# Will this change to a Trainium2 kernel pass its check?

The kernel runs 3 model parts in a row (dinov, qwen, clip) on the 8 cores of one Trainium2 chip. It is written with Tile and Bass and kept as a source tree under src/, which a build step joins into one file. The check builds it, runs it in the instruction-level simulator with the race detector on, and compares the outputs with a reference. The source before the change passes.

## The change

~~~diff
--- a/src/clip/norm.py
+++ b/src/clip/norm.py
@@ -3,23 +3,20 @@
 from src.common.basics import ACTF, ALU, P
 from src.common.norm import by_feature, by_token, centre, feature_sums, mean_plus_eps, rsqrt, RSQRT_SCALE
 from src.common.planner import act, Cost, dve, mm
-from src.clip.config import DIM, early, EPS, GROUP, MT, parts_of, tile_groups
+from src.clip.config import DIM, early, EPS, GROUP, LAYERS, MT, parts_of, tile_groups
 from src.clip.constants import TABLE_OF
 def sums(k, values, no):
     ps = k.bank("t", f32(P, no))
     feature_sums(k.nc, k.ones[:], ps[:], values)
     return ps
-def layer_norm(k, ch, l, which):
+def layer_norm(k, ch, l, which, xb):
     nc, no = k.nc, ch.own
     cols, ln = MT * no, early(ch, l, "ln")
     scratch = lambda name, kind: k.scratch(ln, name, kind)
     x = k.t[f"x_{ch.name}"]
     gain, bias = k.vector(("g_a", "g_m")[which], l), k.vector(("b_a", "b_m")[which], l)
-    yield Cost(("act", act(cols)), join=True, take={ln: 1}, rank=1)
-    xb = scratch("ln_x", bf16(P, MT, no))
-    nc.scalar.copy(xb[:], x[:])
-    yield Cost(("pe", 0.4), chain=True, take={"t": 1}, rank=1)
-    ps = sums(k, xb, no)
+    yield Cost(("pe", 0.4), needs=[xb[1]], take={"t": 1}, rank=1)
+    ps = sums(k, xb[0], no)
     yield Cost(("dve", dve(cols * 1.2)), chain=True, give=("t",), rank=1)
     c = scratch("ln_c", f32(P, MT, no))
     centre(nc, c[:], ps[:], x[:], DIM)
@@ -44,7 +41,7 @@
     yield Cost(("pool", 0.1 + MT * ch.own / 500), join=True, rank=4, needs=[("cols", TABLE_OF[name])])
     x = k.t[f"x_{ch.name}"]
     by_feature(k.nc.gpsimd, x[:], x[:], k.vector(name, l), ALU.add)
-def reduce_partials(k, ch, l, which, rounded=False):
+def reduce_partials(k, ch, l, which):
     nc, cols = k.nc, MT * ch.own
     stored = [("stored", which, l, ch.name, at) for at, _ in tile_groups(ch.n)]
     yield Cost(("pe", mm(cols) + 0.16), take={"t": 1}, needs=stored, rank=1)
@@ -52,18 +49,22 @@
     ps = k.bank("t", f32(P, MT, ch.own))
     own = part[:, bass.ds(k.rank_pe, 1), :, :].rearrange("p o m t -> p (o m) t")
     nc.tensor.matmul(ps[:], k.ident[:], own, start=True, stop=False, skip_group_check=True)
-    parts, out = parts_of(ch, which), x
-    for i, (m0, m1) in enumerate(parts):
+    for i, (m0, m1) in enumerate(parts_of(ch, which)):
         needs = [("pd" if which == "m" else "po", l, ch.name, i)]
         yield Cost(("pe", mm((m1 - m0) * ch.own, GROUP - 1) + 0.1), needs=needs, rank=1)
         for j in range(GROUP - 1):
             nc.tensor.matmul(
                 ps[:, m0:m1], k.ident[:], recv[:, j, m0:m1], start=False, stop=j == GROUP - 2, skip_group_check=True
             )
-    take = {"x_out": 1} if rounded else {}
-    yield Cost(("dve", dve(cols, 0.155)), chain=True, take=take, give=("t",), rank=1)
-    if rounded:
-        out = k.scratch("x_out", "x_out", bf16(P, MT, ch.own))
-    nc.vector.tensor_tensor(out[:], x[:], ps[:], op=ALU.add)
-    return out
+    last = which == "m" and l + 1 == LAYERS
+    resource, name = ("x_out", "x_out") if last else (early(ch, l + (which == "m"), "ln"), "ln_x")
+    event, took = ("rounded", which, l, ch.name), ("dve", dve(cols, 0.155))
+    yield Cost(took, chain=True, take={resource: 1}, give=("t",) if last else (), rank=1, sets=event)
+    xb = k.scratch(resource, name, bf16(P, MT, ch.own))
+    nc.vector.tensor_tensor(xb[:], x[:], ps[:], op=ALU.add)
+    if last:
+        return xb
+    yield Cost(took, give=("t",), rank=1)
+    nc.vector.tensor_tensor(x[:], x[:], ps[:], op=ALU.add)
+    return xb, event
 
--- a/src/clip/stages.py
+++ b/src/clip/stages.py
@@ -52,8 +52,8 @@
     attend(k, ch, l)
     yield Cost(join=True, sets=("attended", l, name), rank=0)
     yield from project_out(k, ch, l)
-    yield from reduce_partials(k, ch, l, "a")
-    yield from layer_norm(k, ch, l, 1)
+    rounded = yield from reduce_partials(k, ch, l, "a")
+    yield from layer_norm(k, ch, l, 1, rounded)
     yield send_cost(("hm", l, name), ch, RINGS)
     all_gather(k, ch, l, "m")
     yield from add_bias(k, ch, l, "b_down")
@@ -87,14 +87,14 @@
         k.plan.later(LATER[name][2 * l])
         yield from ffn_up(k, ch, l, ("hm", l, name))
         yield from ffn_down(k, ch, l)
-        done = yield from reduce_partials(k, ch, l, "m", rounded=l + 1 == LAYERS)
+        rounded = yield from reduce_partials(k, ch, l, "m")
         if l + 1 < LAYERS:
-            yield from layer_norm(k, ch, l + 1, 0)
+            yield from layer_norm(k, ch, l + 1, 0, rounded)
             yield send_cost(("ha", l + 1, name), ch, RINGS)
             all_gather(k, ch, l + 1, "a")
             yield from add_bias(k, ch, l + 1, "b_o")
             yield Cost(("pool", 0.0), needs=[("ha", l + 1, name)])
-    yield from finish(k, ch, done)
+    yield from finish(k, ch, rounded)
 def clip_input(program):
     segment = program.arena.segment("clip.x_in")
     rows = [segment.tile(bf16(P, DIM), name=f"rows_{ch.name}") for ch in CHUNKS]
--- a/src/common/planner.py
+++ b/src/common/planner.py
@@ -67,7 +67,7 @@
         self.marks = []
         self.mark = None
         self.now = 0.0
-        self.log = None
+        self.log = []
         self.fill, self.filled = None, None
         self.after = {}
         self._free = {}
@@ -167,4 +167,5 @@
             self.provide(c.more, t)
             self._finish(s)
         self._threads = None
+        open("plan.txt", "w").write("\n".join(f"{a:.2f} {t:.2f} {n} {c.ops} sets={c.sets} take={c.take} needs={c.needs}" for a, t, n, c in self.log))
 
--- a/src/qwen/plan.py
+++ b/src/qwen/plan.py
@@ -20,8 +20,8 @@
 BESIDE = (
     _BESIDE | {
         3: "h2a r3 h1b", 4: "h2b h3 hs", 7.5: "kv", 8: "bk q0", 8.5: "sk", 9: "b0", 9.5: "q1 p0", 10: "b1 vc",
-        10.5: "p1", 11.5: "vt s0 m0 e0", 15: "t2 c2 z3", 15.5: "t3 c3", 16.5: "av", 17: "o0 o1", 19: "a0 n1a",
-        20: "a1 n1b", 22: "n2a n2b n3 g0 g1",
+        10.5: "p1", 11.5: "vt s0 m0 e0", 15: "t2 c2 z3", 15.5: "t3 c3 av", 16: "o0 o1", 18: "a0 n1a", 19: "a1 n1b",
+        21: "n2a n2b n3 g0 g1",
     },
     _BESIDE | {
         2.5: "h2a r3 h1b", 3.5: "h2b h3 hs", 7: "kv", 7.5: "bk q0", 8: "sk", 8.5: "b0", 9: "q1 p0", 10: "b1 vc",
~~~

## Review

The diff reworks layer_norm and reduce_partials so that a bf16 copy of x is written from PSUM and x is updated afterwards. This look reads src/clip/norm.py, the first file of the diff. Which scratch tiles and resources does layer_norm take and give, and which later step reads x?

~~~text
$ cat -n src/clip/norm.py | sed -n '1,72p'
1	from concourse import bass
2	from src.common.arena import bf16, f32
3	from src.common.basics import ACTF, ALU, P
4	from src.common.norm import by_feature, by_token, centre, feature_sums, mean_plus_eps, rsqrt, RSQRT_SCALE
5	from src.common.planner import act, Cost, dve, mm
6	from src.clip.config import DIM, early, EPS, GROUP, MT, parts_of, tile_groups
7	from src.clip.constants import TABLE_OF
8	def sums(k, values, no):
9	    ps = k.bank("t", f32(P, no))
10	    feature_sums(k.nc, k.ones[:], ps[:], values)
11	    return ps
12	def layer_norm(k, ch, l, which):
13	    nc, no = k.nc, ch.own
14	    cols, ln = MT * no, early(ch, l, "ln")
15	    scratch = lambda name, kind: k.scratch(ln, name, kind)
16	    x = k.t[f"x_{ch.name}"]
17	    gain, bias = k.vector(("g_a", "g_m")[which], l), k.vector(("b_a", "b_m")[which], l)
18	    yield Cost(("act", act(cols)), join=True, take={ln: 1}, rank=1)
19	    xb = scratch("ln_x", bf16(P, MT, no))
20	    nc.scalar.copy(xb[:], x[:])
21	    yield Cost(("pe", 0.4), chain=True, take={"t": 1}, rank=1)
22	    ps = sums(k, xb, no)
23	    yield Cost(("dve", dve(cols * 1.2)), chain=True, give=("t",), rank=1)
24	    c = scratch("ln_c", f32(P, MT, no))
25	    centre(nc, c[:], ps[:], x[:], DIM)
26	    cg = scratch("ln_cg", f32(P, MT, no))
27	    k.plan.fork((Cost(("pool", 0.2 + cols / 480), rank=1), lambda: by_feature(nc.gpsimd, cg[:], c[:], gain, ALU.mult)))
28	    yield Cost(("act", act(cols)), chain=True, rank=1)
29	    sq = scratch("ln_sq", bf16(P, MT, no))
30	    nc.scalar.activation(sq[:], c[:], ACTF.Square)
31	    yield Cost(("pe", 0.4), chain=True, take={"t": 1}, rank=1)
32	    ps = sums(k, sq, no)
33	    yield Cost(("dve", 8 * dve(no, 0.187)), chain=True, give=("t",), rank=1)
34	    var = scratch("ln_var", f32(P, no))
35	    mean_plus_eps(nc, var[:], ps[:], DIM, EPS)
36	    rstd = rsqrt(nc, var[:], lambda name: scratch(f"rs_{name}", f32(P, no))[:])
37	    sets = {"sets": ("normed", l, ch.name)} if which else {}
38	    yield Cost(("dve", 2 * dve(cols * 1.1, 0.145)), join=True, give=(ln,), rank=1, **sets)
39	    by_token(nc, cg[:], cg[:], rstd, RSQRT_SCALE)
40	    k.exchange.settle(kind=("h", ch.name))
41	    own = k.landing("h", ch, l, "am"[which])[:, bass.ds(k.rank_dve, 1), :, :].rearrange("p o m t -> p (o m) t")
42	    k.plan.mark = by_feature(nc.vector, own, cg[:], bias, ALU.add)
43	def add_bias(k, ch, l, name):
44	    yield Cost(("pool", 0.1 + MT * ch.own / 500), join=True, rank=4, needs=[("cols", TABLE_OF[name])])
45	    x = k.t[f"x_{ch.name}"]
46	    by_feature(k.nc.gpsimd, x[:], x[:], k.vector(name, l), ALU.add)
47	def reduce_partials(k, ch, l, which, rounded=False):
48	    nc, cols = k.nc, MT * ch.own
49	    stored = [("stored", which, l, ch.name, at) for at, _ in tile_groups(ch.n)]
50	    yield Cost(("pe", mm(cols) + 0.16), take={"t": 1}, needs=stored, rank=1)
51	    x, part, recv = k.t[f"x_{ch.name}"], k.t[f"part_{ch.name}"], k.landing("recv", ch, l, which)
52	    ps = k.bank("t", f32(P, MT, ch.own))
53	    own = part[:, bass.ds(k.rank_pe, 1), :, :].rearrange("p o m t -> p (o m) t")
54	    nc.tensor.matmul(ps[:], k.ident[:], own, start=True, stop=False, skip_group_check=True)
55	    parts, out = parts_of(ch, which), x
56	    for i, (m0, m1) in enumerate(parts):
57	        needs = [("pd" if which == "m" else "po", l, ch.name, i)]
58	        yield Cost(("pe", mm((m1 - m0) * ch.own, GROUP - 1) + 0.1), needs=needs, rank=1)
59	        for j in range(GROUP - 1):
60	            nc.tensor.matmul(
61	                ps[:, m0:m1], k.ident[:], recv[:, j, m0:m1], start=False, stop=j == GROUP - 2, skip_group_check=True
62	            )
63	    take = {"x_out": 1} if rounded else {}
64	    yield Cost(("dve", dve(cols, 0.155)), chain=True, take=take, give=("t",), rank=1)
65	    if rounded:
66	        out = k.scratch("x_out", "x_out", bf16(P, MT, ch.own))
67	    nc.vector.tensor_tensor(out[:], x[:], ps[:], op=ALU.add)
68	    return out
~~~

layer_norm takes the resource ln for its scratch at line 18 and gives it back at line 38; bank t is taken and given at lines 21, 23, 31, 33, 50, 64; centre reads x at line 25. The diff gives no chain on its second add. This look reads src/common/planner.py, named in the diff. What do chain, join, needs, take and give mean?

~~~text
$ cat -n src/common/planner.py | sed -n '1,80p'
1	import math
2	class Steps:
3	    def __init__(self, *named):
4	        self.named = {name: step for steps in named for name, step in steps.items()}
5	    def run(self, names):
6	        for name in names.split():
7	            self.named[name]()
8	    def at(self, plan, i):
9	        self.run(plan.get(i, ""))
10	def merge(*plans):
11	    out = {}
12	    for plan in plans:
13	        for i, names in plan.items():
14	            out[i] = f"{out.get(i, '')} {names}".strip()
15	    return out
16	def run_all(thread):
17	    for _ in thread:
18	        pass
19	class Cost:
20	    def __init__(
21	        self, *ops, chain=False, join=False, eager=False, take=None, give=(), hold=None, needs=(), sets=None,
22	        lag=0.0, more=None, rank=5,
23	    ):
24	        self.ops, self.chain, self.join, self.eager = ops, chain, join, eager
25	        self.take, self.give, self.hold = take or {}, give, hold
26	        self.needs, self.sets, self.lag, self.more, self.rank = needs, sets, lag, more or {}, rank
27	def mm(n, count=1):
28	    return count * (n / 2000 + 0.0025)
29	def act(n, fixed=0.17):
30	    return fixed + 0.00083 * n
31	def dve(n, fixed=0.09):
32	    return fixed + 0.00104 * n
33	class ArrayClock:
34	    WINDOW, LOW, HIGH, SLOW = 3.4, 1.3, 2.4, 1.65
35	    def __init__(self):
36	        self.busy, self.end, self.warm = self.WINDOW, 0.0, True
37	    def run(self, start, cost):
38	        self.busy *= math.exp(-(start - self.end) / self.WINDOW)
39	        self.warm = self.warm and self.busy >= self.LOW
40	        took = cost if self.warm else cost * self.SLOW
41	        left = math.exp(-took / self.WINDOW)
42	        self.busy = round(self.busy * left + self.WINDOW * (1 - left), 9)
43	        self.warm = self.warm or self.busy > self.HIGH
44	        self.end = start + took
45	        return took
46	class Thread:
47	    def __init__(self, name, gen, priority, start=0.0, parent=None):
48	        self.name, self.gen, self.priority, self.parent = name, gen, priority, parent
49	        self.ready = self.done = start
50	        self.joined = start
51	        self.held = {}
52	        self.forks = 0
53	        self.later = parent.later if parent else 0
54	        self.cost = next(gen, None)
55	NEVER = 1e9
56	HOP = 0.08
57	SLACK = 0.2
58	IDLE, FREE, FILL = 0.7, 0.4, 512 / 2000
59	def _one_by_one(steps):
60	    for cost, emit in steps:
61	        cost.chain = True
62	        yield cost
63	        emit()
64	class Plan:
65	    def __init__(self):
66	        self.events = {}
67	        self.marks = []
68	        self.mark = None
69	        self.now = 0.0
70	        self.log = None
71	        self.fill, self.filled = None, None
72	        self.after = {}
73	        self._free = {}
74	        self._threads = self._running = None
75	        self._end = 0.0
76	    def provide(self, resources, at=0.0):
77	        for name, which in resources.items():
78	            self._free.setdefault(name, []).extend([at, one] for one in which)
79	    def held(self, name, i=0):
80	        return self._running.held[name][i][1]
~~~

This look reads the second half of the file src/common/planner.py, which the diff also patches near line 167: how does the planner choose the next step, book engine time and release events, and what does it do when no step can go?

~~~text
$ cat -n src/common/planner.py | sed -n '81,160p'
81	    def later(self, by):
82	        if self._running:
83	            self._running.later = by
84	    def fork(self, *steps, hands=None):
85	        gen = steps[0] if len(steps) == 1 and hasattr(steps[0], "send") else _one_by_one(steps)
86	        if self._threads is None:
87	            return run_all(gen)
88	        parent = self._running
89	        child = Thread(parent.name, gen, parent.priority, self._end, parent)
90	        if hands is None and not hasattr(steps[0], "send"):
91	            hands = {name: len(parent.held.get(name, ())) for cost, _ in steps for name in cost.give}
92	        for name, count in (hands or {}).items():
93	            mine = parent.held.get(name, [])
94	            child.held[name], parent.held[name] = mine[:count], mine[count:]
95	        parent.forks += 1
96	        self._threads.append(child)
97	    def _start(self, s, clock):
98	        c = s.cost
99	        if c is None or c.join and s.forks:
100	            return NEVER
101	        needs = [*c.needs, *(event for name in c.take for event in self.after.get(name, ()))]
102	        if any(e not in self.events for e in needs):
103	            return NEVER
104	        if any(len(self._free[name]) < n for name, n in c.take.items()):
105	            return NEVER
106	        after = max(s.done, s.joined) + HOP if c.join else s.done + HOP if c.chain else s.ready
107	        at = s.ready if c.eager else max([after, *(self.events[e] for e in needs)])
108	        if not c.eager and c.ops:
109	            at = max(at, clock[c.ops[0][0]])
110	        return max([at, *(sorted(self._free[name])[n - 1][0] for name, n in c.take.items())])
111	    def _finish(self, s):
112	        while s.parent and s.cost is None and not s.forks:
113	            assert not any(s.held.values()), f"{s.name} keeps {s.held}"
114	            self._threads.remove(s)
115	            s.parent.forks -= 1
116	            s.parent.joined = max(s.parent.joined, s.done, s.joined)
117	            s = s.parent
118	    def interleave(self, gens):
119	        clock, array = dict.fromkeys(("pe", "act", "dve", "pool", "dma", "ring"), 0.0), ArrayClock()
120	        self._threads = [Thread(n, g, i) for i, (n, g) in enumerate(gens)]
121	        def fill_gap(at, end):
122	            spare = [which for free, which in sorted(self._free[self.filled]) if free <= at]
123	            n = 0
124	            while spare and at + FILL * (1 if array.warm else array.SLOW) <= end:
125	                at, n = at + array.run(at, FILL), n + 1
126	            if n:
127	                self.fill(n, spare[0])
128	        while True:
129	            starts = ((self._start(s, clock), s) for s in self._threads)
130	            options = [(at, s.cost.rank + s.later, s.priority, s) for at, s in starts if at < NEVER]
131	            if not options:
132	                stuck = [(s.name, s.cost.needs, s.cost.take, s.forks) for s in self._threads if s.cost is not None]
133	                assert not stuck, (stuck, self._free)
134	                break
135	            first = min(o[0] for o in options)
136	            at, _, _, s = min((o for o in options if o[0] <= first + SLACK), key=lambda o: (o[1], o[0], o[2]))
137	            c, t, held = s.cost, at, NEVER
138	            if c.eager:
139	                t = max([s.done + HOP, *(self.events[e] for e in c.needs)])
140	            for i, (engine, cost) in enumerate(c.ops):
141	                t = max(t + (HOP if i else 0), clock[engine])
142	                if engine == "pe":
143	                    if self.fill and t - clock["pe"] > IDLE:
144	                        fill_gap(clock["pe"], t - FREE)
145	                    t += array.run(t, cost)
146	                else:
147	                    t += cost
148	                clock[engine] = t
149	                if i == (len(c.ops) - 1 if c.hold is None else c.hold):
150	                    held = t
151	            for name, n in c.take.items():
152	                cells = sorted(self._free[name])[:n]
153	                self._free[name] = [x for x in self._free[name] if x not in cells]
154	                s.held[name] = s.held.get(name, []) + cells
155	            s.ready = s.ready if c.eager else at
156	            s.done = max(s.done, t)
157	            self.now, self._end, self._running = at, t, s
158	            if c.sets:
159	                self.events[c.sets] = t + c.lag
160	            if self.log is not None:
~~~

A step with chain starts after the previous one is done, join waits for forks, a taken resource must be free at line 104, self.after adds needs, and a stuck plan fails the assertion at line 133. The printed lines stopped at 160. This look reads the tail of src/common/planner.py: what does the log hold, which the new write unpacks, and which held cell does give release?

~~~text
$ cat -n src/common/planner.py | sed -n '158,172p'
158	            if c.sets:
159	                self.events[c.sets] = t + c.lag
160	            if self.log is not None:
161	                self.log.append((at, t, s.name, c))
162	            self.marks.append((t, None))
163	            s.cost = next(s.gen, None)
164	            self.marks[-1] = (t, self.mark)
165	            for name in c.give:
166	                self._free[name] += [[held, which] for _, which in s.held.pop(name)]
167	            self.provide(c.more, t)
168	            self._finish(s)
169	        self._threads = None
~~~

The diff takes the resource named by early, x_out, and bank t, and places them with k.scratch and k.bank. Where over src/ are early, x_out, ln_x, scratch, provide and after defined or set, so that the memory behind each resource can be followed?

~~~text
$ grep -rnE 'early\(|x_out|ln_x|def scratch|def bank|\.provide\(|\.after\b|layer_norm\(|LN_|reduce_partials\(' src
src/qwen/stages.py:102:    k.plan.provide({"th": range(2)})
src/common/arena.py:127:    def banks(self, name, held=False):
src/common/arena.py:129:    def bank(self, bank, kind, name):
src/common/planner.py:72:        self.after = {}
src/common/planner.py:101:        needs = [*c.needs, *(event for name in c.take for event in self.after.get(name, ()))]
src/common/planner.py:167:            self.provide(c.more, t)
src/clip/stages.py:55:    yield from reduce_partials(k, ch, l, "a")
src/clip/stages.py:56:    yield from layer_norm(k, ch, l, 1)
src/clip/stages.py:90:        done = yield from reduce_partials(k, ch, l, "m", rounded=l + 1 == LAYERS)
src/clip/stages.py:92:            yield from layer_norm(k, ch, l + 1, 0)
src/clip/stages.py:138:def banks_of_before(k):
src/clip/stages.py:146:    k.plan.provide(BANKS)
src/clip/first.py:18:    nc, n, fn = k.nc, ch.n, early(ch, 0, "fn")
src/clip/norm.py:12:def layer_norm(k, ch, l, which):
src/clip/norm.py:14:    cols, ln = MT * no, early(ch, l, "ln")
src/clip/norm.py:19:    xb = scratch("ln_x", bf16(P, MT, no))
src/clip/norm.py:47:def reduce_partials(k, ch, l, which, rounded=False):
src/clip/norm.py:63:    take = {"x_out": 1} if rounded else {}
src/clip/norm.py:66:        out = k.scratch("x_out", "x_out", bf16(P, MT, ch.own))
src/clip/config.py:50:                self.plan.provide({resource: range(count)})
src/clip/config.py:53:        self.plan.after.update(AFTER)
src/clip/config.py:54:    def scratch(self, resource, name, kind, i=0):
src/clip/config.py:57:    def bank(self, resource, kind, i=0):
src/clip/config.py:59:def early(ch, l, resource):
src/clip/config.py:72:    "ln_c": (0, 1280), "ln_cg": (0, 1280), "ln_x": (0, 640), "ln_sq": (0, 640), "ln_var": (0, 128),
src/clip/config.py:82:            "ln_c": (3, 1280), "ln_cg": (1, 1280), "ln_x": (1, 640), "ln_sq": (1, 640), "ln_var": (2, 128),
src/clip/config.py:87:        "x_out": (3, {"x_out": (6, 640)}),
src/clip/output.py:24:    yield Cost(("pe", mm(P, 10)), ("act", act(640)), join=True, take={"t": 2}, give=("t", "x_out"), rank=1)
src/clip/attention.py:41:    res = lambda name: early(ch, l, name)
src/clip/attention.py:83:    res = lambda name: early(ch, l, name)
~~~

The log holds four-tuples, which the new write unpacks, and give pops the thread's whole list of that resource after the step's instructions are emitted. The list pointed to src/clip/config.py lines 50 to 87 for early, scratch and the placement of ln_x and x_out. This look reads there: which memory, which names, how many cells and which after events stand behind each?

~~~text
$ cat -n src/clip/config.py | sed -n '38,112p'
38	        where = {0: "early_keep", 1: f"b_{slot}" if slot else "b_keep"}.get(ch.index, "keep")
39	        return self.tile(f"{name}_{ch.name}", kind, where, slot and f"{slot}_{ch.name}")
40	    def landing(self, what, ch, l, which):
41	        early = ch is CHUNKS[0] and (what, l, which) in (("h", 0, "m"), ("recv", 0, "a"))
42	        return self.t[f"{what}_{ch.name}{'0' if early else ''}"]
43	    def reserve(self):
44	        for slot, (first, each) in KEEP.items():
45	            self.segment("keep").reserve(slot, each, 1, first)
46	        self._home = {}
47	        for segment, table in SCRATCH.items():
48	            for resource, (count, tiles) in table.items():
49	                self._home[resource] = segment
50	                self.plan.provide({resource: range(count)})
51	                for name, (first, each) in tiles.items():
52	                    self.segment(segment).reserve(f"{resource}.{name}", each, count, first)
53	        self.plan.after.update(AFTER)
54	    def scratch(self, resource, name, kind, i=0):
55	        segment = self.segment(self._home[resource])
56	        return segment.tile_at(f"{resource}.{name}", self.plan.held(resource, i), kind, name)
57	    def bank(self, resource, kind, i=0):
58	        return self.arena.bank(self.plan.held(resource, i), kind, f"ps_{resource}")
59	def early(ch, l, resource):
60	    name = f"{resource}{ch.index}"
61	    return name if l == 0 and any(name in table for table in SCRATCH.values()) else resource
62	def tile_groups(n, count=MT):
63	    size = 4 if n == P else 5
64	    return [(at, min(size, count - at)) for at in range(0, count, size)]
65	def parts_of(ch, which):
66	    if which == "a":
67	        return ((0, MT),)
68	    return ((0, 8), (8, MT)) if ch.n == P else ((0, 5), (5, MT))
69	KEEP = {"part_c": (1, 1280), "hid_c": (1, 2560), "x_c": (1, 640)}
70	_FN = {"fn_stats": (0, 96), "fn_mv": (0, 32), "fn_var": (0, 32), "fn_r": (0, 32)}
71	_LN = {
72	    "ln_c": (0, 1280), "ln_cg": (0, 1280), "ln_x": (0, 640), "ln_sq": (0, 640), "ln_var": (0, 128),
73	    "rs_y": (0, 128), "rs_r": (0, 128), "rs_p": (0, 128),
74	}
75	SCRATCH = {
76	    "temp": {
77	        "smask": (4, {"smask": (2, 2560)}),
78	        "probs": (5, {"probs": (5, 1280)}),
79	        "pt": (2, {"pt": (0, 2048)}),
80	        "z": (2, {"tanh": (4, 2048), "up_z": (4, 2048)}),
81	        "ln": (2, {
82	            "ln_c": (3, 1280), "ln_cg": (1, 1280), "ln_x": (1, 640), "ln_sq": (1, 640), "ln_var": (2, 128),
83	            "rs_y": (2, 128), "rs_r": (2, 128), "rs_p": (2, 128),
84	        }),
85	        "fn": (2, {name: (7, each) for name, (_, each) in _FN.items()}),
86	        "rowmax": (6, {"rowmax": (7, 32)}),
87	        "x_out": (3, {"x_out": (6, 640)}),
88	    },
89	    "early": {
90	        "smask0": (2, {"smask": (0, 1024)}),
91	        "probs0": (5, {"probs": (0, 512)}),
92	        "pt0": (2, {"pt": (0, 1024)}),
93	        "ln0": (1, _LN),
94	        "fn0": (1, _FN),
95	        "rowmax0": (3, {"rowmax": (0, 32)}),
96	    },
97	    "b_keep": {"fn1": (1, _FN)},
98	    "b_early": {
99	        "smask1": (2, {"smask": (0, 2048)}),
100	        "probs1": (3, {"probs": (0, 1024)}),
101	        "pt1": (1, {"pt": (1, 2048)}),
102	        "rowmax1": (3, {"rowmax": (0, 32)}),
103	    },
104	    "b_ln": {"ln1": (1, _LN)},
105	    "c_early": {"probs2": (2, {"probs": (0, 1280)})},
106	}
107	AFTER = dict.fromkeys(("smask1", "probs1", "rowmax1"), [("normed", 0, "a")]) | {
108	    "z": [("step", 41)], "fn": [("step", 41)], "ln": [("rows_read",)], "probs2": [("attended", 0, "b")],
109	    "probs": [("normed", 0, "b"), ("attended", 0, "c")],
110	}
~~~

ln has 2 cells that every chunk shares after layer 0, with rows_read as an after event; ln0 and ln1 have 1 cell each; x_out has 3 cells. Open hazards so far: t held while ln is awaited (planner cycle), cells of ln_x reused, x overwritten while read, and the qwen schedule moved. This look reads src/clip/stages.py: where does it provide BANKS, and what else runs there?

~~~text
$ cat -n src/clip/stages.py | sed -n '80,158p'
80	            k.exchange.settle(before.first_sent)
81	            make_attention_tiles(k, [ch])
82	        yield from start_stream(k, ch)
83	    for l in range(LAYERS):
84	        if l:
85	            k.plan.later(LATER[name][2 * l - 1])
86	            yield from attention_stream(k, ch, l)
87	        k.plan.later(LATER[name][2 * l])
88	        yield from ffn_up(k, ch, l, ("hm", l, name))
89	        yield from ffn_down(k, ch, l)
90	        done = yield from reduce_partials(k, ch, l, "m", rounded=l + 1 == LAYERS)
91	        if l + 1 < LAYERS:
92	            yield from layer_norm(k, ch, l + 1, 0)
93	            yield send_cost(("ha", l + 1, name), ch, RINGS)
94	            all_gather(k, ch, l + 1, "a")
95	            yield from add_bias(k, ch, l + 1, "b_o")
96	            yield Cost(("pool", 0.0), needs=[("ha", l + 1, name)])
97	    yield from finish(k, ch, done)
98	def clip_input(program):
99	    segment = program.arena.segment("clip.x_in")
100	    rows = [segment.tile(bf16(P, DIM), name=f"rows_{ch.name}") for ch in CHUNKS]
101	    cores = lambda die: [GROUP * die + r for r in range(GROUP)]
102	    block = lambda ch, j: rows[ch.index][BLK * j : BLK * (j + 1), :]
103	    wanted = [
104	        (ch.row0 + BLK * (2 * j + die), block(ch, j), cores(die))
105	        for ch in CHUNKS for j in range(ch.n // BLK) for die in range(DIES)
106	    ]
107	    return HandOver(program.exchange, wanted, rows)
108	def clip_loads(k):
109	    k.w = make_weights(k)
110	    return load_list(k)
111	def prepare_clip(k):
112	    nc = k.nc
113	    k.tile("mask_run", f32(P, 512 + P), "loads")
114	    load_first_gains(k, nc.sync)
115	    for table in (1, 0, 2):
116	        load_vectors(k, table, nc.sync)
117	    load_masks(k)
118	    make_constants(k)
119	def make_early_tiles(k):
120	    for ch, segment in zip(CHUNKS, ("early_land", "b_land")):
121	        make_landing(k, [ch], [0], segment)
122	    ch = CHUNKS[0]
123	    k.tile(f"recv_{ch.name}0", bf16(P, GROUP - 1, MT, ch.own), "early_land")
124	    k.tile(f"h_{ch.name}0", bf16(P, GROUP, MT, ch.own), "early_land")
125	    return early_landing(k), EARLY_KINDS
126	def start_attention(k):
127	    k.rank_pe = k.nc.tensor.snap(k.program.pid_pe % GROUP)
128	    make_attention_tiles(k, CHUNKS[:1])
129	def layer_before(k, before, thread, handed):
130	    for cost in thread:
131	        k.plan.mark = before.last_matmul
132	        yield cost
133	    a, b, _ = (ch.name for ch in CHUNKS)
134	    needs = [("arrived",), ("hm", 0, a), ("k", 0, b), ("v", 0, b)]
135	    yield Cost(("pool", 0.4), needs=needs, sets=("open",), rank=0)
136	    make_stream_tiles(k)
137	    open_exchanges(k, before.rows_left)
138	def banks_of_before(k):
139	    yield Cost(take={"mlp": len(BANKS["mlp"])}, needs=[("step", 41)], more=MORE_BANKS, rank=0)
140	    k.plan.fill = lambda n, bank: k.constants.warm_pe(n, k.arena.bank(bank, f32(P, 512), "warm")[:])
141	    k.plan.filled = "mm"
142	def run_clip(k, handed, before, thread):
143	    for ch in CHUNKS:
144	        k.t[f"rows_{ch.name}"] = handed.tiles[ch.index][0 : ch.n, :]
145	    k.reserve()
146	    k.plan.provide(BANKS)
147	    k.plan.events.update(PLANNED)
148	    chunks = [(ch.name, chunk_stream(k, ch, handed, before)) for ch in CHUNKS]
149	    threads = [
150	        ("q", layer_before(k, before, thread, handed)), ("w", weight_stream(k)), *chunks, ("v", spread_rest(k)),
151	        ("s", store_rows(k, before)), ("m", banks_of_before(k)),
152	    ]
153	    k.plan.interleave(threads)
154	    k.exchange.close()
~~~

The lines showed that run_clip provides BANKS at 146 and that the step at 139 in banks_of_before hands over MORE_BANKS, without the counts. Open hazards: t against ln in the planner, the reuse of ln_x, the early qwen steps. Where over src/ are BANKS, MORE_BANKS, LATER, rows_read, CHUNKS and BESIDE set?

~~~text
$ grep -rnE 'BANKS\b|^LATER|rows_read|^CHUNKS|BESIDE|def finish|\"x_|x_\{|def tile_at|def reserve|fork\(|^LAYERS|^ *(, )?LAYERS' src
src/qwen/stages.py:12:    BESIDE, DOWN_GROUPS, FIRST, FIRST_B, FIRST_LOADS, LAST, LAST_COLUMNS, LAST_GROUPS, LOADS, REDUCES, ROW_TILES, ROWS_BEFORE,
src/qwen/stages.py:76:    plan = merge(BESIDE[0], LOADS[1], REDUCES, ROWS_BEFORE[0])
src/qwen/stages.py:78:    plan, p = merge(BESIDE[1], LOADS[2], LAST_COLUMNS, third, ROWS_BEFORE[1]), passes[1, 0]
src/qwen/stages.py:112:            k.plan.fork((rows_cost(m1 - m0), lambda m0=m0, m1=m1: a.rows(m0, m1)))
src/qwen/stages.py:133:        "a": lambda: k.plan.fork(rows_of_a()),
src/qwen/stages.py:137:        steps |= {f"{'ABC'[b.i]}{i}": lambda b=b, i=i: k.plan.fork(rows_of_b(b, i)) for i in range(len(groups))}
src/qwen/config.py:7:LAYERS = 2
src/qwen/gate.py:34:    def finish_gate(self):
src/qwen/gate.py:44:    def finish_up(self):
src/qwen/gate.py:91:    def finish_gate(self):
src/qwen/gate.py:97:    def finish_up(self):
src/qwen/plan.py:19:_BESIDE = {-0.5: "r2 h1a", 12: "s1 m1 z0 e1", 13: "t0 c0 s2 m2 z1 e2", 14: "t1 c1 s3 m3 z2 e3"}
src/qwen/plan.py:20:BESIDE = (
src/qwen/plan.py:21:    _BESIDE | {
src/qwen/plan.py:26:    _BESIDE | {
src/qwen/steps.py:86:                k.plan.fork((cost, t.finish_gate), hands={"mlp": 1})
src/qwen/steps.py:90:                k.plan.fork((cost, t.finish_up), hands={"mlp": 1, "th": 1})
src/qwen/steps.py:107:                k.plan.fork((cost, t.store), hands={"mlp": 1})
src/qwen/steps.py:115:                k.plan.fork((Cost(("pool", 0.1), needs=needs, rank=0, sets=("sent", d.base + m), lag=lag), send))
src/schedule.py:13:BESIDE_DOWN = {2: "N"} | {i: "L" for i in range(4, 12)}
src/schedule.py:14:BESIDE_THIRD_MLP = {i: "L2" for i in (14, 15, 16, 17, 19)} | {20: "N"}
src/schedule.py:15:BESIDE_LAST_MLP = {3: "M T", 4: "L2", 4.5: "L2"}
src/schedule.py:27:        down_and_rows(dinov, Steps(steps), BESIDE_DOWN)
src/schedule.py:31:        first_mlps(qwen, steps, BESIDE_THIRD_MLP)
src/schedule.py:35:        run_clip(clip, rows, qwen, last_mlp(qwen, rows, landing, kinds, steps, BESIDE_LAST_MLP))
src/common/basics.py:11:PSUM_BANKS = 8
src/common/arena.py:1:from src.common.basics import BANK_BYTES, BF16, F32, I32, PSUM_BANKS
src/common/arena.py:2:from src.common.memory import BANKS, BUFS, check, SEGMENTS
src/common/arena.py:33:    def reserve(self, tag, each, bufs, first=0):
src/common/arena.py:36:    def tile_at(self, tag, which, kind, name):
src/common/arena.py:64:        self._free = list(range(PSUM_BANKS))
src/common/arena.py:128:        return (HeldBanks if held else BankSet)(self, BANKS[name])
src/common/arena.py:131:        assert 0 <= bank and bank + n <= PSUM_BANKS, name
src/common/memory.py:12:    "x_in": [(139744, 162400)],
src/common/memory.py:23:    "x_in": [(169504, 175648)],
src/common/memory.py:56:    "x_in": [(104032, 111712)],
src/common/memory.py:83:BANKS = {
src/common/memory.py:92:_BESIDE = "clip: x_in w_att loads tables early_land early_keep b_land"
src/common/memory.py:101:    "qwen, last MLP": f"{_MLP} send1 send2 recv1 recv2 {_BESIDE} early",
src/common/memory.py:102:    "qwen, last rows": f"{_LAST} send2 recv2 {_BESIDE} w_up b_keep b_part b_hid b_early",
(99 lines in all)
~~~

The list was cut at 40 lines, so BANKS of clip, LATER, CHUNKS and rows_read remain without a printed setting; BESIDE is merged in src/qwen/stages.py lines 76 and 78. The diff moves av, o0, o1, a0 and n2a earlier in its first table. This look reads src/qwen/stages.py from there: which neighbours in the plan do these steps have?

~~~text
$ cat -n src/qwen/stages.py | sed -n '22,101p'
22	    return HandOver(program.exchange, wanted, [rows])
23	def start_qwen(k, handed, rows_before):
24	    k.rows_before = rows_before
25	    k.xrow = [handed.tiles[0][:, x, :] for x in range(2)]
26	    k.obuf = [k.nc.dram_tensor(f"obuf{x}", [OWN, 7 * D], BF16).ap() for x in range(2)]
27	    k.rope, k.work1, k.work, k.small = (k.segment(name) for name in ("rope", "work1", "work", "small"))
28	    k.banks = k.arena.banks("qwen.held", held=True)
29	    both = lambda segment, name, kind: [k.segment(segment).tile(kind, name=f"{name}{x}") for x in range(2)]
30	    k.xt = both("state", "xt", f32(P, KT, OWN))
31	    k.qt = both("att", "qt", bf16(P, HCOLS + 8))
32	    k.yrecv = both("att", "yrecv", bf16(P, OCOLS))
33	    k.hall = [k.segment(f"landing_{'ab'[x]}").tile(bf16(P, N_CORES, OCOLS), name=f"hall{x}") for x in range(2)]
34	    k.make(
35	        "att", hp=bf16(P, 2, 2, KT, OWN), kv=bf16(P, 2, 4, 2, PAIR), vb=bf16(P, 2 * CHUNK),
36	        vt=bf16(P, 5, P), mix=bf16(P, HCOLS), ysend=bf16(P, OCOLS),
37	    )
38	    k.make("first_h", h_first=bf16(P, 2, 2, KT, OWN))
39	    k.make("norm", hs=bf16(P, KT, OWN), late=f32(P, OWN), late_all=f32(P, N_CORES, OWN))
40	    k.make("landing_last", recv=bf16(P, N_CORES, OCOLS))
41	    k.exchange.settle()
42	    handed.arrived("x")
43	    also = [ap for part in rows_before for ap in part.landing]
44	    landing = [k.kv, k.hp, *k.yrecv, *k.hall, k.late_all, k.recv, *also]
45	    k.exchange.open(landing, kinds=20, reads=7)
46	    for x in range(2):
47	        k.nc.vector.memset(k.qt[x][:], 0.0)
48	def first_attention(k, keep_rows):
49	    named = {
50	        "O": lambda: k.load_next(FIRST_LOADS), "K": keep_rows,
51	        "CA": lambda: make_rope_tables(k, 0), "CB": lambda: make_rope_tables(k, 1),
52	        "V0": lambda: spread_vectors(k, 0), "V1": lambda: spread_vectors(k, 1), "MK": lambda: make_masks(k),
53	    }
54	    named |= {f"W{n}": lambda n=n: warm_up(k, n) for n in range(1, 10)}
55	    att = [FirstAttention(k, x) for x in range(2)]
56	    for x, prefix in enumerate("AB"):
57	        norm = (Norm if x else LateNorm)(k, x, "g_m", 0, k.hs[:], f"m0{x}")
58	        k.b_steps = steps_of(att[x], norm)
59	        named |= {f"{prefix}.{name}": step for name, step in k.b_steps.items()}
60	    Steps(named).run(FIRST)
61	def first_mlps(k, named, third):
62	    def beside(layer, x, attention):
63	        reduces = {f"R{i}": (lambda i=i: reduce_down(passes[layer, x], 4 * i, 4 * i + 4)) for i in range(2)}
64	        return attention | {"wl": lambda: join_last_columns(k, layer), "L": k.load_next} | reduces
65	    def second_attention(x):
66	        return steps_of(Attention(k, 1, x), Norm(k, x, "g_m", 1, k.hs[:], f"m1{x}"), passes[0, x])
67	    rows = k.rows_steps = rows_steps(k)
68	    k.make("send", send=bf16(P, N_CORES, OCOLS))
69	    k.banks.start_mlps()
70	    k.make("hid", hid=bf16(P, FT, CHUNK))
71	    order = ((0, 0), (0, 1), (1, 0))
72	    passes = {(layer, x): Pass(k, layer, x, WHOLE, k.hid, k.send, k.recv) for layer, x in order}
73	    plan = merge(FIRST_B, LOADS[0], REDUCES, LAST_COLUMNS)
74	    down = [(passes[0, 0], DOWN_GROUPS)]
75	    run_all(mlp(passes[0, 0], beside(0, 0, k.b_steps), plan, down, sections=((4, 8),), ahead=3, first=4))
76	    plan = merge(BESIDE[0], LOADS[1], REDUCES, ROWS_BEFORE[0])
77	    run_all(mlp(passes[0, 1], beside(0, 1, second_attention(0) | rows), plan, [(passes[0, 1], DOWN_GROUPS)]))
78	    plan, p = merge(BESIDE[1], LOADS[2], LAST_COLUMNS, third, ROWS_BEFORE[1]), passes[1, 0]
79	    run_all(mlp(p, beside(1, 0, second_attention(1) | named | rows), plan, [(p, DOWN_GROUPS)]))
80	    k.chunk_a = passes[1, 0]
81	def rows_steps(k):
82	    pieces, stores = (iter([(part, i) for part in k.rows_before for i in range(len(part.pieces))]) for _ in range(2))
83	    return {"Y": lambda: k.exchange.to_rank0(*next(pieces)), "S": lambda: k.exchange.store(*next(stores))}
84	def rows_cost(tiles, **more):
85	    take = {"take": {"mm": 1}, "give": ("mm",)}
86	    return Cost(("pe", 0.12 * tiles), ("act", 0.1 + 0.12 * tiles), chain=True, rank=1, **take, **more)
87	def sum_cost(rows, m0, m1, **more):
88	    cols = (m1 - m0) * rows.p.span.own
89	    ops = ("pe", mm(cols, N_CORES) + 0.1), ("dve", dve(cols, 0.15))
90	    return Cost(*ops, take={"mm": 1}, give=("mm",), rank=1, **more)
91	def send_rows_cost(join=False, **more):
92	    return Cost(("pool", 0.25), ("ring", 0.8), chain=not join, join=join, rank=0, **more)
93	def last_mlp(k, next_input, landing, kinds, named, beside):
94	    k.orow = k.segment("pt").tile(bf16(P, D), name="orow", tag="pt")
95	    xb = [k.work1.tile(bf16(P, KT, OWN), name=f"xb{x}", tag=("sq", "xg")[x]) for x in range(2)]
96	    def partials(i, run):
97	        kind = bf16(P, N_CORES, KT * run.own)
98	        return [k.segment(f"{name}{i + 1}").tile(kind, name=f"{name}{i + 1}") for name in ("send", "recv")]
99	    runs = [Pass(k, 1, 1, run, k.hid, *partials(i, run), base=i * KT) for i, run in enumerate(RUNS)]
100	    k.next_input = next_input
101	    k.banks = PlannedBanks(k.arena, k.plan)
~~~

BESIDE[0] is merged at line 76 ahead of LOADS[1], REDUCES and ROWS_BEFORE[0], so steps at an equal key keep that order; the lines did not show what av or o0 do. The diff moves each of them by one whole key. This look reads src/qwen/plan.py: does a move carry any step across a reduce or a row step, and how does BESIDE[1] order the same names?

~~~text
$ cat -n src/qwen/plan.py | sed -n '1,50p'
1	FIRST_LOADS = 3 + 4
2	FIRST = """
3	W9 W1 A.xt A.gb A.sq W1 CA A.ga B.xt A.dg V0 A.kb A.kp A.sp A.vp A.kB A.tb A.rm A.kc A.kr A.vm A.kk A.vb A.sk
4	A.q00 O A.qb0 A.q01 B.sq K A.q02 B.gb A.qB0 A.qc0 A.q10 A.qb1 A.qr0 MK A.q11 A.qe0 A.q12 B.ga A.qB1 A.qc1 A.rs
5	B.dg CB A.qr1 B.kb V1 A.qe1 A.s0 A.m0 A.s1 A.e0 A.m1 A.s2 A.m2 A.s3 A.e1 A.m3 B.kp A.e2 A.z0 B.sp A.z1 B.vp A.e3
6	A.t0 A.z2 A.t1 A.c0 A.z3 A.t2 A.vc A.c2 A.t3 A.C1 A.vt A.C3 B.kB B.tb B.rm B.kc A.av B.kr B.vm B.kk B.vb B.sk
7	B.q00 B.qb0 A.o0 B.qb1 A.o1 B.q01 B.q02 B.qB0 B.qc0 B.q10 B.qr0 B.q11 B.qe0 B.q12 B.qB1 B.qc1 A.a0 A.n1a A.G0 A.G1
8	B.qr1 B.rs B.qe1 A.a1 A.n1b A.G2 A.G3 B.s0 B.s1 A.n2a B.m0 A.n2b A.n3 B.e0 B.m1 B.vc B.vt W3
9	"""
10	FIRST_B = {
11	    -16: "e1 s2 z0", -15: "m2 t0", -14: "c0 e2 z1", -13: "s3 t1", -12: "m3 C1", -11: "e3 z2", -10: "t2", -9: "c2 z3",
12	    -7: "t3", -6: "C3", -4: "av", 4: "o0", 5: "o1", 7: "a0 n1a a1 n1b", 11: "n2a n2b n3 g0 g1",
13	}
14	ROWS_BEFORE = (
15	    {i: "Y" for i in (11.5, 12.5, 13.5, 14.5)},
16	    {i: "S" for i in (4, 5, 6, 8.5)} | {i: "Y" for i in (11, 12, 13, 14)},
17	    {i: "S" for i in (6, 7, 8, 9)},
18	)
19	_BESIDE = {-0.5: "r2 h1a", 12: "s1 m1 z0 e1", 13: "t0 c0 s2 m2 z1 e2", 14: "t1 c1 s3 m3 z2 e3"}
20	BESIDE = (
21	    _BESIDE | {
22	        3: "h2a r3 h1b", 4: "h2b h3 hs", 7.5: "kv", 8: "bk q0", 8.5: "sk", 9: "b0", 9.5: "q1 p0", 10: "b1 vc",
23	        10.5: "p1", 11.5: "vt s0 m0 e0", 15: "t2 c2 z3", 15.5: "t3 c3", 16.5: "av", 17: "o0 o1", 19: "a0 n1a",
24	        20: "a1 n1b", 22: "n2a n2b n3 g0 g1",
25	    },
26	    _BESIDE | {
27	        2.5: "h2a r3 h1b", 3.5: "h2b h3 hs", 7: "kv", 7.5: "bk q0", 8: "sk", 8.5: "b0", 9: "q1 p0", 10: "b1 vc",
28	        10.5: "p1", 11: "vt s0 m0 e0", 14.5: "t2 c2 z3", 15: "t3 c3", 15.5: "av", 16: "o0 o1",
29	        18: "a0 n1a a1 n1b", 20: "n2a n2b n3 g0 g1",
30	    },
31	)
32	LOADS = (
33	    {-12: "L L L L", -8: "L L", -4: "L L", 0: "L L L L"} | {i: "L" for i in range(5, 11)},
34	    {1: "L L L"}
35	    | {i: "L" for i in (5, 6, 7, 9, 10, 10.5, 11, 11.5, 12, 12.5, 13, 13.5, 14, 14.5, 15)},
36	    {i: "L" for i in range(5, 14)},
37	)
38	LAST_COLUMNS = {14: "wl"}
39	REDUCES = {25: "R0", 26: "R1"}
40	DOWN_GROUPS = ((0, 4), (4, 8), (8, 10), (10, 12))
41	LAST_GROUPS = (((0, 5), (5, 10), (10, 12)), ((0, 10), (10, 12)))
42	ROW_TILES = 5
43	LAST = {0: "a", 20: "AA", 22: "B0", 27: "B1", 29: "B2", 39: "C0", 41: "C1"}
~~~

No step in the tables crosses a load, a reduce (keys 25 and 26) or a row step when moved; BESIDE[1] runs av at 15.5, o0 at 16 and the last group at 20, so the order of names is kept. The open hazards are bytes behind ln0, ln1, temp, and the t banks. The list pointed to src/common/memory.py: where do those segments lie and beside whom?

~~~text
$ cat -n src/common/memory.py | sed -n '50,129p'
50	    "first_work": [(179808, 187872)],
51	    "early_send": [(52352, 53888)],
52	    "early_hid": [(60032, 65792)],
53	    "early_pt": [(65792, 70592)],
54	}
55	_CLIP = {
56	    "x_in": [(104032, 111712)],
57	    "w_att": [(111712, 139872)],
58	    "loads": [(139872, 143456)],
59	    "tables": [(144736, 145472)],
60	    "w_up": [(27776, 50816), (158752, 161312)],
61	    "w_down": [(175968, 196448), (145472, 148032), (62592, 65152)],
62	    "w_k_next": [(196448, 202848)],
63	    "w_up_next": [(104032, 111712), (6144, 16384), (74432, 79552)],
64	    "early_land": [(74432, 80320)],
65	    "early_keep": [(80320, 89216), (143456, 144736)],
66	    "early": [(205152, TOP), (148896, 151456), (152992, 155712)],
67	    "b_land": [(89216, 90624)],
68	    "b_keep": [(1536, 6144)],
69	    "b_part": [(53376, 55936)],
70	    "b_hid": [(60032, 62592)],
71	    "b_early": [(205152, TOP), (50816, 53376)],
72	    "b_ln": [(205152, 209504)],
73	    "c_early": [(209504, TOP)],
74	    "keep": [(16384, 27776), (171552, 175968), (148032, 158752), (202848, 205152)],
75	    "temp": [
76	        (55936, 60032), (68864, 74432), (90624, 104032), (65792, 68864), (161312, 171552), (205152, TOP),
77	        (50816, 53376), (65152, 65792),
78	    ],
79	}
80	_LAYERS = {"dinov": _DINOV, "qwen": _QWEN, "clip": _CLIP}
81	SEGMENTS = _PROGRAM | {f"{layer}.{name}": r for layer, table in _LAYERS.items() for name, r in table.items()}
82	BUFS = {"dinov.ln1_chunk": 2, "dinov.gate": 3, "dinov.final": 3, "qwen.work": 2, "qwen.small": 2}
83	BANKS = {
84	    "dinov.ln1": {"turned0": 0, "turned1": 1, "q01": (2, 3), "k01": (4, 5), "qk2": (6, 7)},
85	    "dinov.att": {"score0": 0, "score1": 2, "acc": 4, "side": 7},
86	    "dinov.mlp": {f"b{i}": i for i in range(8)},
87	    "dinov.down": {"down": range(5), "turned": (5, 6)},
88	    "qwen.held": {"mlp": range(4), "pairs": (4, 5), "others": (6, 7)},
89	}
90	_LAST = "qwen: pt state work const work1"
91	_MLP = f"{_LAST} hid landing_b w_first w_second w_down"
92	_BESIDE = "clip: x_in w_att loads tables early_land early_keep b_land"
93	PHASES = {
94	    "dinov, LN1": "dinov: const w_raw w_raw_v att x_in ln1 ln1_chunk w_o",
95	    "dinov, attention": "dinov: const w_hidden.0 att exps w_o",
96	    "dinov, hidden tiles": "dinov: const w_hidden late ln2 gate w_down.0 qwen: x_in",
97	    "dinov, down": "dinov: const late w_down rows final qwen: early_send const w_att start x_in",
98	    "qwen, first attention": "qwen: early_send early_hid early_pt state att norm small work w_att const mask rope work1 "
99	    "start junk first_h first_work x_in landing_a landing_b landing_last w_first dinov: rows",
100	    "qwen, MLPs": f"{_MLP} norm small send landing_a w_att att mask rope landing_last",
101	    "qwen, last MLP": f"{_MLP} send1 send2 recv1 recv2 {_BESIDE} early",
102	    "qwen, last rows": f"{_LAST} send2 recv2 {_BESIDE} w_up b_keep b_part b_hid b_early",
103	    "clip": "clip: keep w_up temp x_in w_att loads tables w_down w_k_next early_land early_keep b_land b_keep b_part b_hid",
104	}
105	def check():
106	    for phase, names in PHASES.items():
107	        taken, layer = [(*SEGMENTS["constants"][0], "constants")], None
108	        for name in names.split():
109	            if name.endswith(":"):
110	                layer = name[:-1]
111	                continue
112	            name, _, first = name.partition(".")
113	            ranges = SEGMENTS[f"{layer}.{name}"]
114	            taken += [(start, end, f"{layer}.{name}") for start, end in (ranges[:1] if first else ranges)]
115	        taken.sort()
116	        for (_, end, one), (start, _, other) in zip(taken, taken[1:]):
117	            assert end <= start, f"{phase}: {one} and {other} share bytes"
~~~

ln1 (205152 to 209504) shares bytes with early, b_early and range 5 of temp; AFTER and the attended join order those, and a take at an earlier point still waits on the same events. Open: t held while ln or rows_read is awaited. In src/clip, how many t cells exist, who else takes t, and what sets rows_read?

~~~text
$ grep -rnE 'BANKS = |"t": |"t": range|\("t"|rows_read|"rows_left|def store_rows|PLANNED = |CHUNKS = |^LAYERS|"mm": range' src/clip
src/clip/first.py:9:    yield Cost(("pe", 0.4), take={"t": 1}, rank=4)
src/clip/first.py:10:    ps = k.bank("t", f32(P, MT, no))
src/clip/first.py:14:    yield Cost(("act", act(MT * no)), chain=True, give=("t",), rank=4, sets=("residual", ch.name))
src/clip/norm.py:9:    ps = k.bank("t", f32(P, no))
src/clip/norm.py:21:    yield Cost(("pe", 0.4), chain=True, take={"t": 1}, rank=1)
src/clip/norm.py:23:    yield Cost(("dve", dve(cols * 1.2)), chain=True, give=("t",), rank=1)
src/clip/norm.py:31:    yield Cost(("pe", 0.4), chain=True, take={"t": 1}, rank=1)
src/clip/norm.py:33:    yield Cost(("dve", 8 * dve(no, 0.187)), chain=True, give=("t",), rank=1)
src/clip/norm.py:50:    yield Cost(("pe", mm(cols) + 0.16), take={"t": 1}, needs=stored, rank=1)
src/clip/norm.py:52:    ps = k.bank("t", f32(P, MT, ch.own))
src/clip/norm.py:64:    yield Cost(("dve", dve(cols, 0.155)), chain=True, take=take, give=("t",), rank=1)
src/clip/config.py:4:LAYERS = 2
src/clip/config.py:28:CHUNKS = (Chunk("a", 0, 128, 0), Chunk("b", 1, 128, 256), Chunk("c", 2, 64, 512))
src/clip/config.py:108:    "z": [("step", 41)], "fn": [("step", 41)], "ln": [("rows_read",)], "probs2": [("attended", 0, "b")],
src/clip/output.py:14:        bank = k.bank("t", bf16(ch.own, 5 * P), half)
src/clip/output.py:24:    yield Cost(("pe", mm(P, 10)), ("act", act(640)), join=True, take={"t": 2}, give=("t", "x_out"), rank=1)
src/clip/constants.py:41:    vectors.turn(k.nc, k.ident, k.bank("t", bf16(P, vectors.rows.shape[0])))
src/clip/constants.py:50:        yield Cost(("pe", 0.2), ("dve", 0.25), take={"t": 1}, give=("t",), rank=4, needs=needs, sets=("cols", table))
src/clip/plan.py:3:BANKS, MORE_BANKS = {"mlp": (0, 1, 2), "mm": (3, 7), "s": (4, 5), "t": (6,)}, {"mm": (0, 1), "t": (2,)}
src/clip/plan.py:4:PLANNED = {
src/clip/attention.py:87:    yield Cost(("pe", mm(cols, tiles) + 0.2), join=True, take={"t": 1}, give=give, rank=2)
src/clip/attention.py:88:    ps = k.bank("t", bf16(P, tiles, cols))
src/clip/attention.py:97:        ("dve", 0.1 + (tiles - cut) * cols * 0.0006), join=True, take={} if cut else {res("pt"): 1}, give=("t",), rank=2,
src/clip/comms.py:41:def store_rows(k, before):
src/clip/comms.py:45:    yield Cost(("pool", 0.1), needs=[("vown", 0, "c")], sets=("rows_read",))
~~~

The lines showed t with one bank (6) and bank 2 added by MORE_BANKS, and src/clip/comms.py line 45 setting rows_read after ("vown", 0, "c"). A chunk may now hold t while it awaits ln or rows_read. Two ln holders leave one waiter with one of two t banks; rows_read stays open for a and b both early. Does the check confirm that the changed kernel passes?

## Verdict

1. The change writes the bf16 copy ln_x directly from x plus PSUM, then updates x, and takes ln in reduce_partials instead of layer_norm. It also moves qwen steps earlier and logs the plan.
2. Data order: both adds and centre are DVE steps of one thread, in program order. The t bank is given after the second add is emitted (planner.py 163 to 166). sums takes t afterwards, and the sums step needs the rounded event. Tile likely tracks the tile dependences; that code was not read.
3. Memory: ln1 lies in bytes 205152 to 209504, shared with early, b_early and range 5 of temp. The AFTER events apply to every take (planner.py 101), and attended joins the attention forks (stages.py 53) before ln is taken. The release at norm.py 38 is unchanged, with its join.
4. The heaviest risk is deadlock: t is held while ln is awaited. Bank 6 alone serves first, but ln0 and ln1 have one cell for one chunk each. Once bank 2 is added there are two t banks; three chunks with two ln cells leave one waiter, so one bank stays usable. rows_read waits for vown of chunk c: a and b both waiting earlier would hold both banks. z and fn both wait for step 41, so c is likely ahead; this stays open.
5. The qwen moves cross no load, reduce or row step; BESIDE[1] already runs these steps at similar keys. Bank use there was not read.
6. The log tuples unpack as written. The expected result is a pass.

Forecast: passes.

## The check

~~~text
tile_stack_dinov_qwen_clip.py: 49 modules, 4209 lines
Relative error of output 0 in the simulator: 2.994e-03
Relative error of output 1 in the simulator: 6.160e-03
Relative error of output 2 in the simulator: 6.236e-03
1 passed
~~~

## What the pass rests on

The check confirmed the pass: 1 passed, with relative errors up to 6.236e-03. The wait that stayed open in the review was t held while another resource is awaited. This patch takes away the release of t on the second add in src/clip/norm.py. Does the plan then get stuck, with chunks each holding one t bank and asking for a second?

The second add gives t back before sums takes one, so layer_norm asks for its t cell after the one of reduce_partials is back. Without that give, each chunk keeps the bank of reduce_partials and needs another for sums. src/clip/plan.py line 3 provides bank 6 and later bank 2, so two chunks that both finished their partial sums would likely wait on each other, and the assertion at src/common/planner.py line 133 should refuse the plan at the build.

~~~diff
--- a/src/clip/norm.py
+++ b/src/clip/norm.py
@@ -64,7 +64,7 @@
     nc.vector.tensor_tensor(xb[:], x[:], ps[:], op=ALU.add)
     if last:
         return xb
-    yield Cost(took, give=("t",), rank=1)
+    yield Cost(took, rank=1)
     nc.vector.tensor_tensor(x[:], x[:], ps[:], op=ALU.add)
     return xb, event
 
~~~

Likely a stuck plan at the build: the assertion in interleave prints threads of clip chunks that ask for t while its free list is empty. The simulator would then not run.

~~~text
tile_stack_dinov_qwen_clip.py: 49 modules, 4209 lines
src/main.py:13: in tile_stack_dinov_qwen_clip_kernel
src/schedule.py:35: in schedule__run_program
src/clip/stages.py:153: in clip_stages__run_clip
src/common/planner.py:133: in interleave
E   AssertionError: ([('a', [('rounded', 'a', 1, 'a')], {'t': 1}, 0), ('b', [('rounded', 'a', 1, 'b')], {'t': 1}, 0), ('c', [('stored', 'a', 1, 'c', 0), ('stored', 'a', 1, 'c', 5)], {'t': 1}, 0)], {'smask': [[180.6433786956524, 1], [184.05065869565237, 3], [185.57433869565241, 0], [187.47004869565237, 2]], 'probs': [[180.9285286956524, 3], [182.1215386956524, 4], [187.87338869565235, 0], [188.40588869565235, 1], [190.61036869565234, 2]], 'pt': [[190.23786869565234, 0], [191.43486869565237, 1]], 'z': [[149.87755869565217, 0], [151.60255869565216, 1]], 'ln': [], 'fn': [[0.0, 1], [91.57032999999994, 0]], 'rowmax': [[180.2065286956524, 0], [180.9285286956524, 1], [182.1215386956524, 2], [187.87338869565235, 3], [188.40588869565235, 4], [190.61036869565234, 5]], 'x_out': [[0.0, 0], [0.0, 1], [0.0, 2]], 'smask0': [[40.22238434782609, 1], [42.93328869565218, 0]], 'probs0': [[40.036280000000005, 0], [40.036280000000005, 1], [42.99383, 2], [42.99383, 3], [44.63483, 4]], 'pt0': [[44.30183, 1], [46.91783, 0]], 'ln0': [[76.96628999999999, 0]], 'fn0': [[24.088399999999996, 0]], 'rowmax0': [[40.03
1 failed
~~~

## Why

In src/clip/norm.py the changed reduce_partials, except at the last reduction, keeps its t bank through two adds, into ln_x and into x, and gives it back on the second, before layer_norm takes t for sums. src/clip/plan.py lists bank 6 for t and bank 2 in MORE_BANKS. The changed kernel passed; without that give, the assertion at src/common/planner.py line 133 stopped the build. Chunks a and b stood at the sums step of layer 1, each asking for another t; c asked for one too. The print was cut before t's own list.

The runs do not isolate the order of the adds, the wait for rows_read while t is held, or the moved qwen steps.

Here, giving back the t bank of reduce_partials before layer_norm took t for sums held, and keeping it left the plan stuck.

Read before the verdict: src/clip/norm.py:1-72, src/common/planner.py:1-80, src/common/planner.py:81-160, src/common/planner.py:158-172, src/clip/config.py:38-112, src/clip/stages.py:80-158, src/qwen/stages.py:22-101, src/qwen/plan.py:1-50, src/common/memory.py:50-129.
